# Will this change to a Trainium2 kernel pass its check?

The kernel runs 3 model parts in a row (bitnet, griffin, tinyllama) on the 8 cores of one Trainium2 chip. It is written with Tile and Bass and kept as a source tree under src/, which a build step joins into one file. The check builds it, runs it in the instruction-level simulator with the race detector on, and compares the outputs with a reference. The source before the change passes.

## The change

~~~diff
--- a/src/bitnet/attend.py
+++ b/src/bitnet/attend.py
@@ -13,7 +13,7 @@
         for b in range(2):
             one = both[:, h, b, :]
             nc.gpsimd.affine_select(one, one, [[-1, T]], ALU.is_ge, MASKED, base=HALF_T * h + 80 * b, channel_multiplier=1)
-    nc.vector.tensor_copy(ar.sb("b_maskx")[:], both[:, bass.ds(k.core.half, 1), :, :].squeeze(1))
+    nc.gpsimd.tensor_copy(ar.sb("b_maskx")[:], both[:, bass.ds(k.core.half, 1), :, :].squeeze(1))
 class Unit:
     def __init__(self, k, n, q, kT, v, mask, out):
         self.k, self.n, self.q, self.kT, self.v, self.mask, self.out = k, n, q, kT, v, mask, out
--- a/src/bitnet/load.py
+++ b/src/bitnet/load.py
@@ -14,8 +14,6 @@
         t = k.ar.sb(("b_x0", "b_x1", "b_x2r")[b])
         k.stream.load(t, [(t[:], x[a : a + m, :])])
     rope = k.ar.sb("b_rope")
-    k.nc.gpsimd.memset(rope[64:, :, 2, :], 0.0)
-    k.nc.gpsimd.memset(k.ar.sb("b_kvrow")[64:, :, 2, :], 0.0)
     pieces = []
     for i, name in enumerate(("bitnet_cos", "bitnet_sin")):
         pieces += [(rope[:, i, :2, :], k.ins[name][:256].rearrange("(b p) n -> p b n", p=P)), (rope[:64, i, 2, :], k.ins[name][256:T])]
@@ -51,16 +49,22 @@
             (t[:, :, TAIL_AT + 64 : TAIL_AT + 64 + FF_TAIL], w[:, :, TAIL_AT:]),
         ], after=after)
     assert CHUNKS == 20
-def up_pads(k):
-    for i in range(2):
-        for at in (FF_OWN, UP_AT - 16):
-            k.nc.gpsimd.memset(k.ar.sb(f"b_wgu{i}")[:, :, at : at + 16], 0.0)
-def down(k, after=None):
+def down_part(k, name, last, cols, after):
     w = k.ins["bitnet_w_down"].rearrange("(r f) n -> r f n", f=FF_OWN)
     body = w[:, : FF_BLOCKS * P, :].rearrange("r (j p) n -> p r j n", p=P)
     tail = w[:, FF_BLOCKS * P :, :].rearrange("r p n -> p r n")
-    for name, last, cols in (("b_wd", "b_wdt", own(k.core)), ("b_wdx", "b_wdtx", extra(k.core))):
-        t, u = k.ar.sb(name), k.ar.sb(last)
-        k.stream.load(t, [(t[:, r], body[:, r, :, cols]) for r in range(CORES)], after=after)
-        k.stream.load(u, [(u[:], tail[:, :, cols])], after=after)
+    t, u = k.ar.sb(name), k.ar.sb(last)
+    k.stream.load(t, [(t[:, r], body[:, r, :, cols]) for r in range(CORES)], after=after)
+    k.stream.load(u, [(u[:], tail[:, :, cols])], after=after)
+def down(k):
+    down_part(k, "b_wd", "b_wdt", own(k.core), None)
+def down_extra(k, after):
+    down_part(k, "b_wdx", "b_wdtx", extra(k.core), after)
+def clear(k):
+    nc, ar = k.nc, k.ar
+    nc.gpsimd.memset(ar.sb("b_rope")[64:, :, 2, :], 0.0)
+    nc.gpsimd.memset(ar.sb("b_kvrow")[64:, :, 2, :], 0.0)
+    for i in range(2):
+        for at in (FF_OWN, UP_AT - 16):
+            nc.gpsimd.memset(ar.sb(f"b_wgu{i}")[:, :, at : at + 16], 0.0)
 
--- a/src/bitnet/plan.py
+++ b/src/bitnet/plan.py
@@ -27,9 +27,9 @@
     Item("b_wox", (P, CHUNKS, P), BF, LOAD, B_OUT),
     Item("b_wgu0", (P, 10, UP_AT + FF_BLOCKS * P), BF, LOAD, B_UP),
     Item("b_wgu1", (P, 10, UP_AT + FF_BLOCKS * P), BF, LOAD, B_UP),
-    Item("b_wd", (P, CORES, FF_BLOCKS, 256), BF, B_OUT, B_DOWN),
+    Item("b_wd", (P, CORES, FF_BLOCKS, 256), BF, B_KV, B_DOWN),
     Item("b_wdx", (P, CORES, FF_BLOCKS, P), BF, B_OUT, B_DOWN),
-    Item("b_wdt", (FF_TAIL, CORES, 256), BF, B_OUT, B_DOWN),
+    Item("b_wdt", (FF_TAIL, CORES, 256), BF, B_KV, B_DOWN),
     Item("b_wdtx", (FF_TAIL, CORES, P), BF, B_OUT, B_DOWN),
     Item("b_kvrow", (P, 2, 3, KV_OWN), BF, LOAD, B_Q),
     Item("b_krow", (P, 3, 2, P), BF, B_Q, B_Q),
--- a/src/bitnet/up.py
+++ b/src/bitnet/up.py
@@ -39,7 +39,7 @@
     for part in acts:
         tail.add([(weight(k, c, TAIL_AT), a) for c, a in part])
     square_relu(k, ar.sb("b_hidt")[:], ps[:FF_TAIL], ps[64 : 64 + FF_TAIL], FF_TAIL)
-    k.ex.gather(k.ex.view("ex_t", T, rows=FF_TAIL), ar.sb("b_hidt")[:])
+    k.marks["hid"] = k.ex.gather(k.ex.view("ex_t", T, rows=FF_TAIL), ar.sb("b_hidt")[:])
 def leave(k, j, ps, landing):
     hid = k.ar.sb("b_hid")[:, j, :]
     square_relu(k, hid, ps[0][:], ps[1][:], P)
--- a/src/common/consts.py
+++ b/src/common/consts.py
@@ -5,13 +5,17 @@
     return [
         Item("ident", (P, P), BF, 0, last),
         Item("ident32", (P, P), F32, 0, last),
-        Item("ones", (P, P), BF, 0, last),
+        Item("ones", (P, 512), BF, 0, last),
         Item("ones32", (P, P), F32, 0, last),
         Item("tri", (P, P), BF, 0, last),
         Item("expo", (P, 4), F32, 0, last),
         Item("rows", (P, P), BF, 0, 4),
         Item("cols", (P, P), F32, 0, last),
     ]
+def warm(nc, ar, bank, n):
+    ps = ar.bank(bank, (P, 512), F32)
+    for _ in range(n):
+        nc.tensor.matmul(ps[:], ar.sb("ones")[:, :P], ar.sb("ones")[:], start=True, stop=True)
 def make(nc, ar):
     for name in ("ones", "ones32"):
         nc.gpsimd.memset(ar.sb(name)[:], 1.0)
@@ -21,8 +25,8 @@
     nc.gpsimd.memset(ar.sb("tri")[:], 0.0)
     nc.gpsimd.affine_select(ar.sb("tri")[:], ar.sb("tri")[:], [[-1, P]], ALU.is_ge, MASKED, base=0, channel_multiplier=1)
 class Columns:
-    def __init__(self, nc, ar, stream):
-        self.nc, self.ar, self.stream = nc, ar, stream
+    def __init__(self, nc, ar):
+        self.nc, self.ar = nc, ar
         self.at, self.n, self.first, self.pieces = {}, 0, 0, []
     def _take(self, name, n):
         self.at.setdefault(name, []).extend(range(self.n, self.n + n))
@@ -34,11 +38,9 @@
         self.pieces.append((self._take(name, 1), row.unsqueeze(1).broadcast_to([1, times, row.shape[1]])))
     def load(self, rows):
         t = self.ar.sb(rows)
-        pieces = []
         for at, src in self.pieces:
             dst = t[at, :] if len(src.shape) == 2 else t[at, :].rearrange("r (i n) -> r i n", i=src.shape[1])
-            pieces.append((dst, src))
-        self.stream.load(t, pieces, "small")
+            self.nc.gpsimd.dma_start(out=dst, in_=src)
         self.pieces = []
     def turn(self, rows, bank):
         a, n = self.first, self.n - self.first
--- a/src/common/kit.py
+++ b/src/common/kit.py
@@ -15,6 +15,6 @@
         self.f32, self.core = F32, Core(tc.nc)
         self.ex = Exchange(tc, stack, arena)
         self.stream = Stream(tc)
-        self.cols = Columns(tc.nc, arena, self.stream)
+        self.cols = Columns(tc.nc, arena)
         self.marks = {}
 
--- a/src/griffin/plan.py
+++ b/src/griffin/plan.py
@@ -1,6 +1,6 @@
 from src.common.arena import Item
 from src.common.dims import BF, CORES, F32, P
-from src.common.stages import B_DOWN, B_UP, G_DOWN, G_GATE, G_OUT, G_PROJ, G_UP, LOAD, T_OUT, T_QKV
+from src.common.stages import B_DOWN, B_UP, G_DOWN, G_GATE, G_OUT, G_PROJ, G_UP, T_OUT, T_QKV
 from src.griffin.config import CHUNKS, FF_BLOCKS, FF_OWN, OWN, T, TAPS
 ITEMS = [
     Item("g_wu", (P, CHUNKS, 256), BF, B_UP, G_PROJ),
@@ -11,12 +11,12 @@
     Item("g_wg", (P, CHUNKS, FF_OWN), BF, B_DOWN, G_UP),
     Item("g_wm", (P, CHUNKS, FF_OWN), BF, B_DOWN, G_UP),
     Item("g_wd", (P, CORES * FF_BLOCKS, 256), BF, B_DOWN, G_DOWN),
-    Item("g_col", (P, 32), F32, LOAD, G_DOWN),
+    Item("g_col", (P, 32), F32, B_DOWN, G_DOWN),
     Item("g_xg", (P, OWN), BF, B_DOWN, G_PROJ),
     Item("g_sq", (P, OWN), BF, B_DOWN, G_OUT),
     Item("g_part", (1, T), F32, B_DOWN, G_UP),
     Item("g_rstd", (P, T), F32, G_PROJ, G_UP),
-    Item("g_pad", (P, 2, T + TAPS - 1), F32, LOAD, G_PROJ),
+    Item("g_pad", (P, 2, T + TAPS - 1), F32, B_DOWN, G_PROJ),
     Item("g_tmp", (P, T), F32, G_PROJ, G_UP, 6),
     Item("g_side", (P, 2, T), F32, G_PROJ, G_GATE),
     Item("g_u", (P, 2, T), F32, G_PROJ, G_GATE),
--- a/src/schedule.py
+++ b/src/schedule.py
@@ -14,19 +14,22 @@
 from src.tinyllama import out as t_out
 from src.tinyllama import qkv as t_qkv
 def start(k):
+    k.nc.scalar.preload_act_table(ACT.Exp)
+    load.clear(k)
+    consts.make(k.nc, k.ar)
     load.inputs(k)
+    consts.warm(k.nc, k.ar, 7, 14)
     load.kv(k)
     load.queries(k)
     load.residual(k)
+    load.out(k)
+    load.up(k)
+    attend.masks(k)
+def later_columns(k):
     load.gains(k)
     g_load.columns(k)
     t_load.columns(k)
     k.cols.load("rows")
-    load.out(k)
-    load.up(k)
-    consts.make(k.nc, k.ar)
-    load.up_pads(k)
-    attend.masks(k)
 def tables_of_all(k):
     rates.columns(k)
     proj.zero_pad(k)
@@ -40,6 +43,8 @@
     norm_in.turn_x(k)
     norm_in.stats(k)
     qkv.kv(k)
+    load.down(k)
+    later_columns(k)
     norm_in.rope_tables(k)
     weave = Weave()
     weave.add(qkv.queries(k, 0) + qkv.queries(k, 1))
@@ -51,33 +56,34 @@
     weave.fill(2)
     qkv.turn_keys(k)
     attend.run(k, weave)
-    load.down(k, k.marks["mix"])
     out.run(k)
+    load.down_extra(k, k.marks["x2"])
     for t, name in (("g_wu", "w_u"), ("g_wy", "w_y"), ("g_wr", "w_r"), ("g_wi", "w_i")):
         g_load.weight(k, t, name, k.marks["x2"])
     g_load.weight(k, "g_wo", "w_o", k.marks["x2"])
     up.run(k)
+    for t, name in (("g_wg", "w_mgate"), ("g_wm", "w_mup")):
+        g_load.weight(k, t, name, k.marks["hid"])
     tables_of_all(k)
     down.run(k, enter.ready)
     k.nc.scalar.preload_act_table(ACT.Gelu_apprx_tanh)
-    for t, name in (("g_wg", "w_mgate"), ("g_wm", "w_mup"), ("g_wd", "w_mdown")):
-        g_load.weight(k, t, name, k.marks["y0"])
 def griffin(k):
     proj.run(k)
-    t_load.cache(k, "t_k", "tinyllama_k_past", k.marks["u"])
+    g_load.weight(k, "g_wd", "w_mdown", k.marks["u"])
     gates.run(k)
-    cache.turn_keys(k, range(6))
+    t_load.cache(k, "t_k", "tinyllama_k_past", k.marks["g"])
     down.rows(k)
     g_out.run(k)
     t_load.cache(k, "t_v", "tinyllama_v_past", k.marks["x2b"])
     t_load.weights(k, k.marks["x2b"])
-    cache.turn_keys(k, range(6, 12))
+    cache.turn_keys(k, range(6))
     g_up.run(k)
     t_load.out_weight(k, k.marks["x2b"])
     g_down.run(k, t_enter.ready)
     k.nc.scalar.preload_act_table(ACT.Exp)
 def tinyllama(k):
     t_enter.rows(k)
+    cache.turn_keys(k, range(6, 12))
     g_down.rows(k)
     t_enter.mine(k)
     t_enter.rstd(k)
--- a/src/tinyllama/plan.py
+++ b/src/tinyllama/plan.py
@@ -1,6 +1,6 @@
 from src.common.arena import Item
 from src.common.dims import BF, CORES, F32, P
-from src.common.stages import G_DOWN, G_GATE, G_UP, LOAD, T_ATTN, T_OUT, T_QKV
+from src.common.stages import G_DOWN, G_GATE, G_UP, B_DOWN, T_ATTN, T_OUT, T_QKV
 from src.tinyllama.config import B, CHUNKS, D, E, G, KEYS, NB, PAIRS, QUADS, ROWS, S, SC
 ITEMS = [
     Item("t_k", (P, NB, SC * E), BF, G_GATE, G_UP),
@@ -10,12 +10,12 @@
     Item("t_wk", (P, CHUNKS, 2 * E), BF, G_UP, T_QKV),
     Item("t_wv", (P, CHUNKS, E), BF, G_UP, T_QKV),
     Item("t_wo", (P, 4, D), BF, G_DOWN, T_OUT),
-    Item("t_rot", (P, 2, E), BF, LOAD, T_QKV),
-    Item("t_rot32", (P, 3, 2, E), F32, LOAD, LOAD),
-    Item("t_maskn", (P, 2, NB), BF, LOAD, T_ATTN),
-    Item("t_mask4", (P, 4), F32, LOAD, T_ATTN),
-    Item("t_mask16", (P, 16), F32, LOAD, LOAD),
-    Item("t_sel", (96, 24), BF, LOAD, T_OUT),
+    Item("t_rot", (P, 2, E), BF, B_DOWN, T_QKV),
+    Item("t_rot32", (P, 3, 2, E), F32, B_DOWN, B_DOWN),
+    Item("t_maskn", (P, 2, NB), BF, B_DOWN, T_ATTN),
+    Item("t_mask4", (P, 4), F32, B_DOWN, T_ATTN),
+    Item("t_mask16", (P, 16), F32, B_DOWN, B_DOWN),
+    Item("t_sel", (96, 24), BF, B_DOWN, T_OUT),
     Item("t_xg", (P, 2 * B), BF, G_DOWN, T_QKV),
     Item("t_sq", (P, 2 * B), BF, G_DOWN, T_QKV),
     Item("t_part", (1, B), F32, G_DOWN, T_QKV),
@@ -27,7 +27,7 @@
     Item("t_rstd", (P, NB), F32, T_QKV, T_QKV),
     Item("t_qb", (P, 4, NB), BF, T_QKV, T_QKV),
     Item("t_kb", (P, NB), BF, T_QKV, T_QKV),
-    Item("t_qs", (P, QUADS, 2, 32), BF, LOAD, T_ATTN),
+    Item("t_qs", (P, QUADS, 2, 32), BF, B_DOWN, T_ATTN),
     Item("t_knew", (P, NB), BF, T_QKV, T_ATTN),
     Item("t_vnew", (NB, E), BF, T_QKV, T_ATTN),
     Item("t_p", (P, 2, KEYS), BF, T_ATTN, T_ATTN),
~~~

## Review

The change moves weight loads earlier, clears pads first, widens the ones tile, and shortens several lifetimes in the plans. The first question is how the schedule before the change orders the stages, and which functions run in each.

~~~text
$ cat -n src/schedule.py | sed -n '1,80p'
1	from src.bitnet import attend, down, load, norm_in, out, qkv, up
2	from src.common import consts
3	from src.common.dims import ACT
4	from src.common.weave import Weave
5	from src.griffin import down as g_down
6	from src.griffin import enter, gates, proj, rates
7	from src.griffin import load as g_load
8	from src.griffin import out as g_out
9	from src.griffin import up as g_up
10	from src.tinyllama import attend as t_attend
11	from src.tinyllama import cache, tables
12	from src.tinyllama import enter as t_enter
13	from src.tinyllama import load as t_load
14	from src.tinyllama import out as t_out
15	from src.tinyllama import qkv as t_qkv
16	def start(k):
17	    load.inputs(k)
18	    load.kv(k)
19	    load.queries(k)
20	    load.residual(k)
21	    load.gains(k)
22	    g_load.columns(k)
23	    t_load.columns(k)
24	    k.cols.load("rows")
25	    load.out(k)
26	    load.up(k)
27	    consts.make(k.nc, k.ar)
28	    load.up_pads(k)
29	    attend.masks(k)
30	def tables_of_all(k):
31	    rates.columns(k)
32	    proj.zero_pad(k)
33	    tables.rotation(k)
34	    tables.masks(k)
35	    tables.selector(k)
36	    tables.zero_queries(k)
37	def bitnet(k):
38	    start(k)
39	    norm_in.gains(k)
40	    norm_in.turn_x(k)
41	    norm_in.stats(k)
42	    qkv.kv(k)
43	    norm_in.rope_tables(k)
44	    weave = Weave()
45	    weave.add(qkv.queries(k, 0) + qkv.queries(k, 1))
46	    weave.rest()
47	    norm_in.residual(k)
48	    k.cols.turn("rows", 1)
49	    weave.add(qkv.queries(k, 2))
50	    qkv.pick(k)
51	    weave.fill(2)
52	    qkv.turn_keys(k)
53	    attend.run(k, weave)
54	    load.down(k, k.marks["mix"])
55	    out.run(k)
56	    for t, name in (("g_wu", "w_u"), ("g_wy", "w_y"), ("g_wr", "w_r"), ("g_wi", "w_i")):
57	        g_load.weight(k, t, name, k.marks["x2"])
58	    g_load.weight(k, "g_wo", "w_o", k.marks["x2"])
59	    up.run(k)
60	    tables_of_all(k)
61	    down.run(k, enter.ready)
62	    k.nc.scalar.preload_act_table(ACT.Gelu_apprx_tanh)
63	    for t, name in (("g_wg", "w_mgate"), ("g_wm", "w_mup"), ("g_wd", "w_mdown")):
64	        g_load.weight(k, t, name, k.marks["y0"])
65	def griffin(k):
66	    proj.run(k)
67	    t_load.cache(k, "t_k", "tinyllama_k_past", k.marks["u"])
68	    gates.run(k)
69	    cache.turn_keys(k, range(6))
70	    down.rows(k)
71	    g_out.run(k)
72	    t_load.cache(k, "t_v", "tinyllama_v_past", k.marks["x2b"])
73	    t_load.weights(k, k.marks["x2b"])
74	    cache.turn_keys(k, range(6, 12))
75	    g_up.run(k)
76	    t_load.out_weight(k, k.marks["x2b"])
77	    g_down.run(k, t_enter.ready)
78	    k.nc.scalar.preload_act_table(ACT.Exp)
79	def tinyllama(k):
80	    t_enter.rows(k)
~~~

The old order loads the small rows inside start (lines 21-24); norm_in.gains runs at line 39, and the change places the column loads after qkv.kv. The question is what norm_in.gains and its neighbours read, and whether they read the rows or column tiles.

~~~text
$ cat -n src/bitnet/norm_in.py | sed -n '1,80p'
1	from src.bitnet.config import CHUNKS, D, EPS, SCALE, T
2	from src.common.dims import ACT, ALU, BF, P, blocks
3	from src.common.matmul import Turns
4	from src.common.norms import columns_to_rows, rsqrt_mean
5	def x_rows(k, b):
6	    return k.ar.sb(("b_x0", "b_x1", "b_x2r")[b])
7	def turn_x(k):
8	    nc, ar = k.nc, k.ar
9	    for c in range(CHUNKS):
10	        ps = ar.bank(c % 4, (P, T), k.f32)
11	        for b, (a, m) in enumerate(blocks(T)):
12	            nc.tensor.matmul(ps[:, a : a + m], x_rows(k, b)[:, c::CHUNKS], ar.sb("ident")[:m, :m], start=True, stop=True)
13	        gain = ar.sb("b_ga32")[:, c : c + 1]
14	        if c % 5 in (1, 3):
15	            nc.scalar.activation(ar.sb("b_xT")[:, c, :], ps[:], ACT.Copy, scale=gain)
16	        else:
17	            nc.vector.tensor_scalar(ar.sb("b_xT")[:, c, :], ps[:], gain, None, ALU.mult)
18	def gains(k):
19	    k.nc.vector.tensor_copy(k.ar.sb("b_ga32")[:], k.ar.sb("b_ga")[:])
20	def stats(k):
21	    nc, ar = k.nc, k.ar
22	    st = ar.sb("b_stat")
23	    for b, (_, m) in enumerate(blocks(T)):
24	        nc.scalar.activation(ar.sb("b_junk")[:m, :], x_rows(k, b)[:], ACT.Square, accum_out=st[:m, b : b + 1])
25	    rsqrt_mean(nc, ar, st[:, 3:6], st[:, 0:3], T, D, EPS)
26	def rope_tables(k):
27	    nc, ar = k.nc, k.ar
28	    rows = ar.bank(4, (P, T), k.f32)
29	    columns_to_rows(nc, ar, rows, ar.sb("b_stat")[:, 3:6], T)
30	    rstd = ar.sb("b_rstd")
31	    nc.vector.tensor_scalar(rstd[:], rows[:], SCALE, None, ALU.mult)
32	    for i, name in enumerate(("b_cosq", "b_sinq")):
33	        ps = ar.bank(5 + i, (P, T), BF)
34	        for h in range(2):
35	            for b, (a, m) in enumerate(blocks(T)):
36	                nc.tensor.transpose(ps[64 * h : 64 * h + 64, a : a + m], ar.sb("b_rope")[:m, i, b, :], ar.sb("ident")[:m, :m])
37	        nc.vector.tensor_tensor(ar.sb(name)[:], ps[:], rstd[:], ALU.mult)
38	    nc.vector.tensor_scalar(ar.sb("b_sinq")[64:], ar.sb("b_sinq")[64:], -1.0, None, ALU.mult)
39	def residual(k):
40	    nc, ar = k.nc, k.ar
41	    turns = Turns(nc, ar, (5, 6))
42	    out = ar.sb("b_xres")
43	    for j in range(2):
44	        ps = turns.bank((P, T))
45	        for b, (a, m) in enumerate(blocks(T)):
46	            rows = ar.sb("b_xown")[:, b, :] if b < 2 else ar.sb("b_xownb")[:]
47	            turns.turn(ps[:, a : a + m], rows[:, j * P : (j + 1) * P])
48	        turns.leave(out[:, j * T : (j + 1) * T], ps[:])
49	    ps = turns.bank((P, 160))
50	    for b in range(2):
51	        turns.turn(ps[:, 80 * b : 80 * b + 80], ar.sb("b_xext")[:, b, :])
52	    turns.leave(out[:, 2 * T :], ps[:])
~~~

The lifetimes in the plans are written with stage names. The question is which number each of those stages has in the common stages file.

~~~text
$ grep -rnE 'LOAD *=|B_OUT *=|B_DOWN *=|LOAD, B_|range\([0-9]+\)$' src
src/common/stages.py:1:LOAD, B_IN, B_KV, B_Q, B_ATTN, B_OUT, B_UP, B_DOWN, G_PROJ, G_GATE, G_OUT, G_UP, G_DOWN, T_QKV, T_ATTN, T_OUT = range(16)
src/bitnet/plan.py:6:    Item("b_x0", (P, D), BF, LOAD, B_IN),
src/bitnet/plan.py:7:    Item("b_x1", (P, D), BF, LOAD, B_IN),
src/bitnet/plan.py:8:    Item("b_x2r", (64, D), BF, LOAD, B_IN),
src/bitnet/plan.py:9:    Item("b_junk", (P, D), BF, LOAD, B_IN),
src/bitnet/plan.py:10:    Item("b_ga", (P, CHUNKS), BF, LOAD, B_IN),
src/bitnet/plan.py:11:    Item("b_ga32", (P, CHUNKS), F32, LOAD, B_IN),
src/bitnet/plan.py:12:    Item("b_xown", (P, 2, 256), BF, LOAD, B_Q),
src/bitnet/plan.py:13:    Item("b_xownb", (64, 256), BF, LOAD, B_Q),
src/bitnet/plan.py:14:    Item("b_xext", (80, 2, P), BF, LOAD, B_Q),
src/bitnet/plan.py:17:    Item("b_stat", (P, 16), F32, LOAD, B_DOWN),
src/bitnet/plan.py:18:    Item("b_rope", (P, 2, 3, 64), BF, LOAD, B_Q),
src/bitnet/plan.py:23:    Item("b_wkv", (P, 2, CHUNKS * KV_OWN), BF, LOAD, B_KV),
src/bitnet/plan.py:24:    Item("b_wq", (P, CHUNKS, 256), BF, LOAD, B_Q),
src/bitnet/plan.py:25:    Item("b_wqx", (P, CHUNKS, P), BF, LOAD, B_ATTN),
src/bitnet/plan.py:26:    Item("b_wo", (P, CHUNKS, 256), BF, LOAD, B_OUT),
src/bitnet/plan.py:27:    Item("b_wox", (P, CHUNKS, P), BF, LOAD, B_OUT),
src/bitnet/plan.py:28:    Item("b_wgu0", (P, 10, UP_AT + FF_BLOCKS * P), BF, LOAD, B_UP),
src/bitnet/plan.py:29:    Item("b_wgu1", (P, 10, UP_AT + FF_BLOCKS * P), BF, LOAD, B_UP),
src/bitnet/plan.py:34:    Item("b_kvrow", (P, 2, 3, KV_OWN), BF, LOAD, B_Q),
src/bitnet/plan.py:42:    Item("b_masks", (80, 2, 2, T), BF, LOAD, B_IN),
src/bitnet/plan.py:43:    Item("b_maskx", (80, 2, T), BF, LOAD, B_ATTN),
~~~

Stages are LOAD 0 to T_OUT 15; rows lives over stages 0 to 4, and norm_in reads b_ga32 rather than cols. The question is how the arena places items.

~~~text
$ cat -n src/common/arena.py | sed -n '1,57p'
1	from dataclasses import dataclass
2	from src.common.dims import row_bytes
3	SBUF_BYTES = 190 * 1024
4	BANK_BYTES = 2048
5	BANKS = 8
6	ALIGN = 64
7	@dataclass(frozen=True)
8	class Item:
9	    name: str
10	    shape: tuple
11	    dtype: object
12	    first: int
13	    last: int
14	    copies: int = 1
15	    def one(self):
16	        return -(-row_bytes(self.shape, self.dtype) // ALIGN) * ALIGN
17	    def bytes(self):
18	        return self.one() * self.copies
19	def pack(items):
20	    placed, offsets = [], {}
21	    for it in sorted(items, key=lambda i: (-i.bytes(), i.first, i.name)):
22	        live = sorted((o, o + n) for o, n, a, b in placed if a <= it.last and it.first <= b)
23	        at = 0
24	        for lo, hi in live:
25	            if lo - at >= it.bytes():
26	                break
27	            at = max(at, hi)
28	        assert at + it.bytes() <= SBUF_BYTES, f"arena: no room for {it.name} at {at}, {it.bytes()} bytes"
29	        assert it.name not in offsets, f"arena: {it.name} is listed twice"
30	        offsets[it.name] = at
31	        placed.append((at, it.bytes(), it.first, it.last))
32	    return offsets
33	class Arena:
34	    def __init__(self, tc, stack, items):
35	        self.items = {it.name: it for it in items}
36	        self.offsets = pack(items)
37	        self.pool = stack.enter_context(tc.sbuf_pool(name="arena", bufs=1))
38	        self.banks = stack.enter_context(tc.psum_pool(name="banks", bufs=1))
39	        self.tiles, self.turn, self.made = {}, {}, 0
40	    def _tile(self, it, copy):
41	        self.made += 1
42	        tag = f"{it.name}_{self.made}"
43	        return self.pool.tile(list(it.shape), it.dtype, name=tag, tag=tag, offset=self.offsets[it.name] + copy * it.one())
44	    def sb(self, name):
45	        if name not in self.tiles:
46	            self.tiles[name] = self._tile(self.items[name], 0)
47	        return self.tiles[name]
48	    def next(self, name):
49	        it = self.items[name]
50	        n = self.turn.get(name, 0)
51	        self.turn[name] = n + 1
52	        return self._tile(it, n % it.copies)
53	    def bank(self, k, shape, dtype):
54	        assert k * BANK_BYTES + row_bytes(shape, dtype) <= BANKS * BANK_BYTES, shape
55	        self.made += 1
56	        tag = f"bank{k}_{self.made}"
57	        return self.banks.tile(list(shape), dtype, name=tag, tag=tag, offset=k * BANK_BYTES)
~~~

The answer on gains is that it copies b_ga. The question here is which bitnet tiles share stages B_KV to B_DOWN with b_wd and b_wdt, and their sizes.

~~~text
$ cat -n src/bitnet/plan.py | sed -n '1,59p'
1	from src.bitnet.config import CHUNKS, D, FF_BLOCKS, FF_TAIL, HALF_T, KV_OWN, OWN, T, UP_AT
2	from src.common.arena import Item
3	from src.common.dims import BF, CORES, F32, P
4	from src.common.stages import B_ATTN, B_DOWN, B_IN, B_KV, B_OUT, B_Q, B_UP, G_OUT, LOAD, T_OUT
5	ITEMS = [
6	    Item("b_x0", (P, D), BF, LOAD, B_IN),
7	    Item("b_x1", (P, D), BF, LOAD, B_IN),
8	    Item("b_x2r", (64, D), BF, LOAD, B_IN),
9	    Item("b_junk", (P, D), BF, LOAD, B_IN),
10	    Item("b_ga", (P, CHUNKS), BF, LOAD, B_IN),
11	    Item("b_ga32", (P, CHUNKS), F32, LOAD, B_IN),
12	    Item("b_xown", (P, 2, 256), BF, LOAD, B_Q),
13	    Item("b_xownb", (64, 256), BF, LOAD, B_Q),
14	    Item("b_xext", (80, 2, P), BF, LOAD, B_Q),
15	    Item("b_xT", (P, CHUNKS, T), BF, B_IN, B_ATTN),
16	    Item("b_xres", (P, OWN), F32, B_IN, B_OUT),
17	    Item("b_stat", (P, 16), F32, LOAD, B_DOWN),
18	    Item("b_rope", (P, 2, 3, 64), BF, LOAD, B_Q),
19	    Item("b_rstd", (P, T), F32, B_IN, B_Q),
20	    Item("b_cosq", (P, T), F32, B_IN, B_ATTN),
21	    Item("b_sinq", (P, T), F32, B_IN, B_ATTN),
22	    Item("b_turn", (P, T), F32, B_Q, B_ATTN, 4),
23	    Item("b_wkv", (P, 2, CHUNKS * KV_OWN), BF, LOAD, B_KV),
24	    Item("b_wq", (P, CHUNKS, 256), BF, LOAD, B_Q),
25	    Item("b_wqx", (P, CHUNKS, P), BF, LOAD, B_ATTN),
26	    Item("b_wo", (P, CHUNKS, 256), BF, LOAD, B_OUT),
27	    Item("b_wox", (P, CHUNKS, P), BF, LOAD, B_OUT),
28	    Item("b_wgu0", (P, 10, UP_AT + FF_BLOCKS * P), BF, LOAD, B_UP),
29	    Item("b_wgu1", (P, 10, UP_AT + FF_BLOCKS * P), BF, LOAD, B_UP),
30	    Item("b_wd", (P, CORES, FF_BLOCKS, 256), BF, B_OUT, B_DOWN),
31	    Item("b_wdx", (P, CORES, FF_BLOCKS, P), BF, B_OUT, B_DOWN),
32	    Item("b_wdt", (FF_TAIL, CORES, 256), BF, B_OUT, B_DOWN),
33	    Item("b_wdtx", (FF_TAIL, CORES, P), BF, B_OUT, B_DOWN),
34	    Item("b_kvrow", (P, 2, 3, KV_OWN), BF, LOAD, B_Q),
35	    Item("b_krow", (P, 3, 2, P), BF, B_Q, B_Q),
36	    Item("b_krot", (P, 3, 2, P), BF, B_Q, B_Q),
37	    Item("b_ktmp", (P, 4, 3, 2, 64), F32, B_Q, B_Q),
38	    Item("b_kT", (P, 2, T), BF, B_Q, B_ATTN),
39	    Item("b_v", (P, 3, 2, P), BF, B_Q, B_ATTN),
40	    Item("b_qT", (P, 3, T), BF, B_Q, B_ATTN),
41	    Item("b_qx", (P, HALF_T), BF, B_Q, B_ATTN),
42	    Item("b_masks", (80, 2, 2, T), BF, LOAD, B_IN),
43	    Item("b_maskx", (80, 2, T), BF, LOAD, B_ATTN),
44	    Item("b_p", (P, T), BF, B_ATTN, B_ATTN, 6),
45	    Item("b_pT", (P, 3, P), BF, B_ATTN, B_ATTN, 3),
46	    Item("b_soft", (P, 4), F32, B_ATTN, B_ATTN, 6),
47	    Item("b_mix", (P, OWN), BF, B_ATTN, B_OUT),
48	    Item("b_x2", (P, OWN), F32, B_OUT, B_DOWN),
49	    Item("b_x2g", (P, OWN), BF, B_OUT, B_UP),
50	    Item("b_sq", (P, OWN), BF, B_OUT, B_OUT),
51	    Item("b_part", (1, T), F32, B_OUT, B_UP),
52	    Item("b_rstd2", (P, T), F32, B_UP, B_UP),
53	    Item("b_act", (P, 3, T), F32, B_UP, B_UP, 2),
54	    Item("b_hid", (P, FF_BLOCKS, T), BF, B_UP, B_DOWN),
55	    Item("b_hidt", (FF_TAIL, T), BF, B_UP, B_DOWN),
56	    Item("b_y", (P, OWN), BF, B_DOWN, G_OUT),
57	    Item("b_yrow", (P, 3, 256), BF, B_DOWN, T_OUT),
58	    Item("b_yrowx", (80, 2, P), BF, B_DOWN, T_OUT),
59	]
~~~

Each item gets a fixed offset from the sizes and stages, so lifetime ends matter. Hazards: t_k is read after stage G_UP by cache.turn_keys, early b_wd bytes, core registers on gpsimd, and arena room. The question is what the full tinyllama plan lists.

~~~text
$ cat -n src/tinyllama/plan.py | sed -n '1,40p'
1	from src.common.arena import Item
2	from src.common.dims import BF, CORES, F32, P
3	from src.common.stages import G_DOWN, G_GATE, G_UP, LOAD, T_ATTN, T_OUT, T_QKV
4	from src.tinyllama.config import B, CHUNKS, D, E, G, KEYS, NB, PAIRS, QUADS, ROWS, S, SC
5	ITEMS = [
6	    Item("t_k", (P, NB, SC * E), BF, G_GATE, G_UP),
7	    Item("t_kT", (P, PAIRS, S), BF, G_GATE, T_ATTN),
8	    Item("t_v", (P, NB, SC * E), BF, G_UP, T_ATTN),
9	    Item("t_wq", (P, CHUNKS, G * E), BF, G_UP, T_QKV),
10	    Item("t_wk", (P, CHUNKS, 2 * E), BF, G_UP, T_QKV),
11	    Item("t_wv", (P, CHUNKS, E), BF, G_UP, T_QKV),
12	    Item("t_wo", (P, 4, D), BF, G_DOWN, T_OUT),
13	    Item("t_rot", (P, 2, E), BF, LOAD, T_QKV),
14	    Item("t_rot32", (P, 3, 2, E), F32, LOAD, LOAD),
15	    Item("t_maskn", (P, 2, NB), BF, LOAD, T_ATTN),
16	    Item("t_mask4", (P, 4), F32, LOAD, T_ATTN),
17	    Item("t_mask16", (P, 16), F32, LOAD, LOAD),
18	    Item("t_sel", (96, 24), BF, LOAD, T_OUT),
19	    Item("t_xg", (P, 2 * B), BF, G_DOWN, T_QKV),
20	    Item("t_sq", (P, 2 * B), BF, G_DOWN, T_QKV),
21	    Item("t_part", (1, B), F32, G_DOWN, T_QKV),
22	    Item("t_mine", (CORES, NB), F32, T_QKV, T_QKV),
23	    Item("t_x", (P, CHUNKS, NB), BF, T_QKV, T_QKV),
24	    Item("t_tail", (P, 2, 2, 24), BF, G_DOWN, T_QKV),
25	    Item("t_row", (24, 512), BF, G_DOWN, T_QKV),
26	    Item("t_stat", (P, 8), F32, T_QKV, T_ATTN),
27	    Item("t_rstd", (P, NB), F32, T_QKV, T_QKV),
28	    Item("t_qb", (P, 4, NB), BF, T_QKV, T_QKV),
29	    Item("t_kb", (P, NB), BF, T_QKV, T_QKV),
30	    Item("t_qs", (P, QUADS, 2, 32), BF, LOAD, T_ATTN),
31	    Item("t_knew", (P, NB), BF, T_QKV, T_ATTN),
32	    Item("t_vnew", (NB, E), BF, T_QKV, T_ATTN),
33	    Item("t_p", (P, 2, KEYS), BF, T_ATTN, T_ATTN),
34	    Item("t_pT", (P, SC + 1, ROWS), BF, T_ATTN, T_ATTN),
35	    Item("t_pick", (P, 2, 4 * E), F32, T_ATTN, T_ATTN),
36	    Item("t_mix", (P, 2, E), BF, T_ATTN, T_ATTN),
37	    Item("t_mixT", (P, 4, NB), BF, T_ATTN, T_OUT),
38	    Item("t_po", (NB, D), BF, T_OUT, T_OUT),
39	    Item("t_y", (24, 2, D), BF, T_OUT, T_OUT),
40	]
~~~

The hazard of t_k being read late needs the reader. The question is what cache.turn_keys reads, writes, and which banks it uses.

~~~text
$ cat -n src/tinyllama/cache.py | sed -n '1,12p'
1	from src.common.matmul import Turns
2	from src.common.dims import P
3	from src.tinyllama.config import E, PAIRS, S, SC
4	def turn_keys(k, pairs=range(PAIRS)):
5	    ar = k.ar
6	    turns = Turns(k.nc, ar, (4, 5))
7	    for i in pairs:
8	        ps = turns.bank((P, S))
9	        for o in range(2):
10	            for c in range(SC):
11	                turns.turn(ps[o * E : o * E + E, c * P : c * P + P], ar.sb("t_k")[:, 2 * i + o, c * E : c * E + E])
12	        turns.leave(ar.sb("t_kT")[:, i, :], ps[:])
~~~

The packing needs all tiles that compete for bytes from B_DOWN to G_DOWN. The question is which griffin tiles exist, with their shapes and stages.

~~~text
$ cat -n src/griffin/plan.py | sed -n '1,31p'
1	from src.common.arena import Item
2	from src.common.dims import BF, CORES, F32, P
3	from src.common.stages import B_DOWN, B_UP, G_DOWN, G_GATE, G_OUT, G_PROJ, G_UP, LOAD, T_OUT, T_QKV
4	from src.griffin.config import CHUNKS, FF_BLOCKS, FF_OWN, OWN, T, TAPS
5	ITEMS = [
6	    Item("g_wu", (P, CHUNKS, 256), BF, B_UP, G_PROJ),
7	    Item("g_wy", (P, CHUNKS, 256), BF, B_UP, G_PROJ),
8	    Item("g_wr", (P, CHUNKS, 256), BF, B_UP, G_GATE),
9	    Item("g_wi", (P, CHUNKS, 256), BF, B_UP, G_GATE),
10	    Item("g_wo", (P, CHUNKS, 256), BF, B_UP, G_OUT),
11	    Item("g_wg", (P, CHUNKS, FF_OWN), BF, B_DOWN, G_UP),
12	    Item("g_wm", (P, CHUNKS, FF_OWN), BF, B_DOWN, G_UP),
13	    Item("g_wd", (P, CORES * FF_BLOCKS, 256), BF, B_DOWN, G_DOWN),
14	    Item("g_col", (P, 32), F32, LOAD, G_DOWN),
15	    Item("g_xg", (P, OWN), BF, B_DOWN, G_PROJ),
16	    Item("g_sq", (P, OWN), BF, B_DOWN, G_OUT),
17	    Item("g_part", (1, T), F32, B_DOWN, G_UP),
18	    Item("g_rstd", (P, T), F32, G_PROJ, G_UP),
19	    Item("g_pad", (P, 2, T + TAPS - 1), F32, LOAD, G_PROJ),
20	    Item("g_tmp", (P, T), F32, G_PROJ, G_UP, 6),
21	    Item("g_side", (P, 2, T), F32, G_PROJ, G_GATE),
22	    Item("g_u", (P, 2, T), F32, G_PROJ, G_GATE),
23	    Item("g_ub", (P, OWN), BF, G_PROJ, G_GATE),
24	    Item("g_gate", (P, 7, T), F32, G_GATE, G_GATE, 2),
25	    Item("g_mix", (P, OWN), BF, G_GATE, G_OUT),
26	    Item("g_x2", (P, OWN), F32, G_OUT, G_DOWN),
27	    Item("g_x2g", (P, OWN), BF, G_OUT, G_UP),
28	    Item("g_hid", (P, FF_BLOCKS, T), BF, G_UP, G_DOWN),
29	    Item("g_y", (P, OWN), BF, G_DOWN, T_QKV),
30	    Item("g_yrow", (P, 2, 256), BF, G_DOWN, T_OUT),
31	]
~~~

cache.turn_keys reads t_k, whose stages stay G_GATE to G_UP, while the change calls it for pairs 6 to 11 after g_down.run and t_enter.rows. The question is which bitnet, griffin and tinyllama size constants the packing uses.

~~~text
$ grep -rnE '^(T|D|B|G|E|S|SC|NB|KEYS|QUADS|ROWS|PAIRS|CHUNKS|KV_OWN|HALF_T|UP_AT|TAIL_AT|FF[A-Z_]*|OWN|CORES|P|BF|F32|HEADS)\b.* = |^def row_bytes|^    return .*(prod|shape)|size' src
src/griffin/config.py:1:T, D = 256, 2048
src/griffin/config.py:2:CHUNKS = D // 128
src/griffin/config.py:3:OWN = 2 * T
src/griffin/config.py:7:FF_OWN = 512
src/griffin/config.py:8:FF_BLOCKS = FF_OWN // 128
src/griffin/rates.py:7:    rate, size, e, soft = k.cols.span("g_rate", 0, 2), c[:, 8:10], c[:, 10:12], c[:, 12:14]
src/griffin/rates.py:8:    nc.vector.scalar_tensor_tensor(size, rate, -1.0, rate, ALU.mult, ALU.max)
src/griffin/rates.py:9:    nc.scalar.activation(e, size, ACT.Exp, scale=-1.0)
src/common/dims.py:2:CORES = 8
src/common/dims.py:4:P = 128
src/common/dims.py:5:BF = mybir.dt.bfloat16
src/common/dims.py:6:F32 = mybir.dt.float32
src/common/dims.py:10:def size_of(dtype):
src/common/dims.py:12:def row_bytes(shape, dtype):
src/common/dims.py:13:    n = size_of(dtype)
src/tinyllama/config.py:1:B, D = 48, 2048
src/tinyllama/config.py:2:CHUNKS = D // 128
src/tinyllama/config.py:3:NB = B // 2
src/tinyllama/config.py:4:PAIRS, QUADS = NB // 2, NB // 4
src/tinyllama/config.py:5:G, E = 8, 64
src/tinyllama/config.py:6:S, SC = 640, 5
src/tinyllama/config.py:7:KEYS = S + NB
src/tinyllama/config.py:8:ROWS = NB * G
src/bitnet/config.py:1:T, D = 320, 2560
src/bitnet/config.py:2:CHUNKS = D // 128
src/bitnet/config.py:4:HALF_T = T // 2
src/bitnet/config.py:7:OWN = 2 * T + HALF_T
src/bitnet/config.py:8:KV_OWN = 80
src/bitnet/config.py:9:FF = 3456
src/bitnet/config.py:10:FF_OWN = FF // 8
src/bitnet/config.py:11:FF_BLOCKS = FF_OWN // 128
src/bitnet/config.py:12:FF_TAIL = FF_OWN - 128 * FF_BLOCKS
src/bitnet/config.py:14:TAIL_AT = 128 * FF_BLOCKS
src/bitnet/config.py:15:UP_AT = TAIL_AT + 128
~~~

The printed lines place tiles by size, first stage and name, clear of placed tiles whose stages overlap. The question is what the Tile pages say of tiles placed at an explicit offset which overlap an older tile that is read later.

~~~text
$ grep -rnE 'offset=|overlap|released|same bytes' docs
(library or docs, not printed)
~~~

The grep in docs pointed to 02-tile.md on hand-placed tiles. The question is what these lines say of an older tile whose access comes after a newer tile on its bytes was written.

~~~text
$ cat -n docs/trainium-docs/programming-models/02-tile.md | sed -n '40,75p'
(library or docs, not printed)
~~~

The docs say that the first write of a hand-placed tile waits for the last use of the tiles written before it on its bytes. Packing the sizes puts t_k at 102400 to 117760, and no tile of a later first stage covers it. The question is who reads ones and ones32, as ones is widened now.

~~~text
$ grep -rnE '"ones|gpsimd|dma_start|"ident32"' src
src/griffin/down.py:33:        k.nc.sync.dma_start(out=dst, in_=rows[:, :, b * 256 : b * 256 + 256])
src/griffin/proj.py:40:    k.nc.gpsimd.memset(k.ar.sb("g_pad")[:, :, : TAPS - 1], 0.0)
src/common/stream.py:15:                engine.dma_start(out=out, in_=in_).then_inc(sem, 16)
src/common/consts.py:7:        Item("ident32", (P, P), F32, 0, last),
src/common/consts.py:8:        Item("ones", (P, P), BF, 0, last),
src/common/consts.py:9:        Item("ones32", (P, P), F32, 0, last),
src/common/consts.py:16:    for name in ("ones", "ones32"):
src/common/consts.py:17:        nc.gpsimd.memset(ar.sb(name)[:], 1.0)
src/common/consts.py:18:    nc.gpsimd.memset(ar.sb("expo")[:], -0.5)
src/common/consts.py:19:    nc.gpsimd.affine_select(ar.sb("ident32")[:], ar.sb("ones32")[:], [[-1, P]], ALU.is_equal, 0.0, base=0, channel_multiplier=1)
src/common/consts.py:20:    nc.vector.tensor_copy(ar.sb("ident")[:], ar.sb("ident32")[:])
src/common/consts.py:21:    nc.gpsimd.memset(ar.sb("tri")[:], 0.0)
src/common/consts.py:22:    nc.gpsimd.affine_select(ar.sb("tri")[:], ar.sb("tri")[:], [[-1, P]], ALU.is_ge, MASKED, base=0, channel_multiplier=1)
src/common/norms.py:7:            nc.gpsimd.tensor_tensor(out[:rows, at], out[:rows, at], ar.sb("expo")[:rows, at], ALU.pow)
src/common/norms.py:11:        nc.tensor.matmul(ps[:, a : a + m], one, ar.sb("ident32")[:m, :m], start=True, stop=True)
src/common/norms.py:14:        nc.tensor.matmul(ps[:m, b : b + 1], parts[:, a : a + m], ar.sb("ones32")[:CORES, :1], start=True, stop=True)
src/common/norms.py:18:        nc.tensor.matmul(ps[:], ar.sb("ones")[:, :1], sq[:, j * n : j * n + n], start=j == 0, stop=j == 1)
src/tinyllama/tables.py:8:    nc.gpsimd.memset(same, 1.0)
src/tinyllama/tables.py:9:    nc.gpsimd.memset(turn[:, :, 32:], 1.0)
src/tinyllama/tables.py:10:    nc.gpsimd.memset(turn[:, :, :32], -1.0)
src/tinyllama/tables.py:13:            nc.gpsimd.affine_select(out, out, [[-1, n]], ALU.is_equal, 0.0, base=base, channel_multiplier=1)
src/tinyllama/tables.py:18:    nc.gpsimd.memset(ar.sb("t_maskn")[:], 0.0)
src/tinyllama/tables.py:19:    nc.gpsimd.memset(ar.sb("t_mask16")[:], 1.0)
src/tinyllama/tables.py:22:        nc.gpsimd.affine_select(out, out, [[-8, n]], ALU.is_ge, fill, base=first, channel_multiplier=1)
src/tinyllama/tables.py:23:        nc.gpsimd.affine_select(out, out, [[8, n]], ALU.is_ge, fill, base=7 - first, channel_multiplier=-1)
src/tinyllama/tables.py:27:    same = ar.sb("ident32")[:96, :96].rearrange("p (q j) -> p j q", j=24)
src/tinyllama/tables.py:31:    k.nc.gpsimd.memset(k.ar.sb("t_qs")[:], 0.0)
src/tinyllama/out.py:29:            nc.sync.dma_start(out=out[24 * o + 12 * h : 24 * o + 12 * h + 12, :], in_=ar.sb("t_y")[12 * o : 12 * o + 12, h, :])
src/bitnet/down.py:22:    nc.gpsimd.memset(ar.sb("b_yrow")[64:, 2, :], 0.0)
src/bitnet/down.py:42:        nc.sync.dma_start(out=dst, in_=body[:m, :, b * 256 : b * 256 + 256])
src/bitnet/down.py:47:            nc.sync.dma_start(out=dst, in_=extra[:, 4 * h : 4 * h + 4, b * P : b * P + P])
src/bitnet/up.py:15:    nc.gpsimd.tensor_tensor(out, c, b, ALU.mult)
src/bitnet/attend.py:11:    nc.gpsimd.memset(both[:], 0.0)
src/bitnet/attend.py:15:            nc.gpsimd.affine_select(one, one, [[-1, T]], ALU.is_ge, MASKED, base=HALF_T * h + 80 * b, channel_multiplier=1)
src/bitnet/load.py:17:    k.nc.gpsimd.memset(rope[64:, :, 2, :], 0.0)
src/bitnet/load.py:18:    k.nc.gpsimd.memset(k.ar.sb("b_kvrow")[64:, :, 2, :], 0.0)
src/bitnet/load.py:57:            k.nc.gpsimd.memset(k.ar.sb(f"b_wgu{i}")[:, :, at : at + 16], 0.0)
src/bitnet/qkv.py:20:    for s, (name, copy) in enumerate((("b_krow", nc.vector.tensor_copy), ("b_v", nc.gpsimd.tensor_copy))):
src/bitnet/qkv.py:46:    nc.gpsimd.tensor_tensor(out, a[:], b[:], ALU.add)
src/bitnet/out.py:23:    one = ar.sb("ones")[:, :1]
~~~

In src the tile ones is read as its first column in norms.py 18 and out.py 23. The hazards of the early b_wd bytes and of arena room are worked out from the plan sizes. The remaining question is whether the changed kernel passes the check.

## Verdict

1. The change loads b_wd after qkv.kv, moves the column loads to gpsimd DMAs, delays t_k and cache.turn_keys, widens ones, and starts several tiles at B_DOWN.
2. A tile's first write waits for the last use of older tiles on its bytes, so a tile used past its stage could deadlock.
3. Heaviest risk: t_k ends at G_UP in the plan, yet pairs 6 to 11 are read after t_enter.rows. arena.pack puts t_k at 102400 to 117760. No tile of a later first stage covers t_k, so it holds.
4. b_wd at 86016 to 98304 covers b_junk, b_x0 and b_masks; b_wdt at 141312 covers b_x2r. Their uses (norm_in.py 12, 24, attend.masks) precede the load.
5. The top of the arena is likely about 192500 of 194560 bytes.
6. ones is read as its first column (norms.py 18, out.py 23); warm fills bank 7 with exactly 2048 bytes.
7. Open: core.half on gpsimd was not read to the end; it likely holds.

Forecast: passes.

## The check

~~~text
tile_stack_bitnet_griffin_tinyllama.py: 42 modules, 1457 lines
Relative error of output 0 in the simulator: 5.034e-03
Relative error of output 1 in the simulator: 6.501e-03
Relative error of output 2 in the simulator: 6.590e-03
1 passed
~~~

## What the pass rests on

The check passed, with relative errors of 5.034e-03 to 6.590e-03. The stage of b_wd is what keeps its early load from sharing bytes with attention tiles. The question is whether taking back only this stage stops the kernel, and at the build or in the run.

load.down now writes b_wd right after qkv.kv, and down.py reads it after attention. The first stage B_KV in bitnet/plan.py keeps the arena from giving its bytes to tiles of stages B_KV to B_ATTN. With B_OUT, arena.pack likely puts b_wd at 86016 to 98304 and b_p at 85504 to 89344. Each b_p write on those bytes then waits for the last read of b_wd in down.run, which stands behind attention in the order of manual_schedule, so a cycle of waits should stop the build.

~~~diff
--- a/src/bitnet/plan.py
+++ b/src/bitnet/plan.py
@@ -27,7 +27,7 @@
     Item("b_wox", (P, CHUNKS, P), BF, LOAD, B_OUT),
     Item("b_wgu0", (P, 10, UP_AT + FF_BLOCKS * P), BF, LOAD, B_UP),
     Item("b_wgu1", (P, 10, UP_AT + FF_BLOCKS * P), BF, LOAD, B_UP),
-    Item("b_wd", (P, CORES, FF_BLOCKS, 256), BF, B_KV, B_DOWN),
+    Item("b_wd", (P, CORES, FF_BLOCKS, 256), BF, B_OUT, B_DOWN),
     Item("b_wdx", (P, CORES, FF_BLOCKS, P), BF, B_OUT, B_DOWN),
     Item("b_wdt", (FF_TAIL, CORES, 256), BF, B_KV, B_DOWN),
     Item("b_wdtx", (FF_TAIL, CORES, P), BF, B_OUT, B_DOWN),
~~~

A deadlock at the build is likely: Tile's scheduler should report a tile slot that is never released, since a b_qT tile waits for b_wd, whose last read lies behind attention. The 8 cores should never run.

~~~text
tile_stack_bitnet_griffin_tinyllama.py: 42 modules, 1457 lines
E   concourse.bass_interp.DeadlockException: Deadlock detected!
E   Tile b_qT_69_515 (needed by I-521, InstTensorTensor from src/bitnet/qkv.py:46) is waiting for a slot of tag 'b_qT_69' (without tag= or offset=, a tile's tag is its name) of pool 'arena' (bufs=1); live tiles on the bytes of that tag's free slots: b_wd_58_436.
E   If tiles on the same bytes must be live at the same time, give one of them other bytes, for example with offset= or a larger ring window.
Core 0 deadlocked waiting for tile slot b_qT_69_515 (space=SB, bytes=245760, tag=Some("b_qT_69_arena_95")) in I-521
(cores stuck: [0]; every core's waits and its program are in check.log)
1 failed
~~~

## Why

The changed kernel passes. In src/schedule.py, load.down now stands right after qkv.kv, and src/bitnet/plan.py starts b_wd at B_KV, so arena.pack keeps its bytes apart from tiles of stages B_KV to B_ATTN. With only that stage set back to B_OUT, the build stopped in Tile's scheduler: b_qT, a tile of stages B_Q to B_ATTN needed at src/bitnet/qkv.py:46, waited for bytes on which b_wd was still live, and down.run comes after attention in the schedule. The runs do not isolate the changes to t_k, b_wdt or the gpsimd work. In these runs, the kernel held where the load of b_wd stood no earlier than the first stage that the plan gives it, and failed where the load came before that stage.

Read before the verdict: src/schedule.py:1-80, src/bitnet/norm_in.py:1-80, src/common/arena.py:1-57, src/bitnet/plan.py:1-59, src/tinyllama/plan.py:1-40, src/tinyllama/cache.py:1-12, src/griffin/plan.py:1-31, docs/trainium-docs/programming-models/02-tile.md:40-75.
